# Will this change to a Trainium2 kernel pass its check?

The kernel runs 3 model parts in a row (siglip, confl, internlm) on the 8 cores of one Trainium2 chip. It is written with Tile and Bass and kept as a source tree under src/, which a build step joins into one file. The check builds it, runs it in the instruction-level simulator with the race detector on, and compares the outputs with a reference. The source before the change passes.

## The change

~~~diff
--- a/src/common/plan.py
+++ b/src/common/plan.py
@@ -14,7 +14,7 @@
 def tables():
     yield chain(0, 2176, ("ident", [128, 128], BF), ("sel", [128, 2, 32], BF), ("gsum", [128, 128], F), ("selg", [4, 128], BF), ("perm", [128, 128], BF),
                 ("fold", [128, 32], F), ("ident32", [128, 128], F))
-    yield chain(2176, 11072, ("colS", [128, 18], BF), ("colC", [128, 96], BF), ("vecS", [128, 64], F), ("vecC", [128, 96], F), ("taps", [128, 15], F),
+    yield chain(2176, 11072, ("biasA", [128, 9], BF), ("gainA", [128, 9], F), ("colC", [128, 96], BF), ("vecS", [128, 64], F), ("vecC", [128, 96], F), ("taps", [128, 15], F),
                 ("brow", [4, 8, 288], BF), ("qkvb", [128, 6], F))
     yield chain(11072, 22528, ("xown", [128, 2, 288], F), ("xn0", [128, 288], BF), ("xn1", [128, 288], BF), ("tmp0", [128, 288], F), ("tmp1", [128, 288], F),
                 ("normO", [128, 2, 256], BF), ("hsend0", [128, 288], BF), ("hsend1", [128, 288], BF), ("st", [128, 2, 6], F),
--- a/src/common/sems.py
+++ b/src/common/sems.py
@@ -3,7 +3,7 @@
 con_pool con_dve col_act fin fin1 fin2 res_in vec_in2 vec_in3 n1_dve n1_pe n1_evd n1_act qk_pe qk_dve qk_act v_pe v_act v_dve res_pe res_act
 vec_in cst_dve cst_pool vec_pe vec_dve rot_pe rot_dve rot_act tab_pe tab_dve tab_act
 glu_pe glu_act glu_dve cv_pe cv_dve cv_tr cv_act
-sent kt_pe kt_act il_pe il_dve il_act fold_dve il_fold fold_pe fold_w hand_pe y_dve""".split()
+sent kt_pe kt_act il_pe il_dve il_act fold_dve il_fold fold_pe fold_w fold_k hand_pe y_dve""".split()
 HALVES = ["own_pe", "own_dve"]
 REMOTE = ["gat0", "gat1", "sct00", "sct01", "sct10", "sct11", "conv", "yout0", "yout1", "last", "free"]
 class Sems:
--- a/src/schedule.py
+++ b/src/schedule.py
@@ -22,7 +22,6 @@
     vectors.load(nc.scalar, vs, a["rowS"], s.vec_in)
     splan.load(nc, a, stream, ins)
     consts.make(nc, a, s)
-    entry.residual_load(nc, a, s, ins, nc.scalar.partition_id())
     splan.load_rest(nc, a, stream, ins)
     pid = nc.sync.partition_id()
     cplan.load(nc, a, stream, ins, pid)
@@ -35,7 +34,9 @@
     ps, loaded = a.f32(7, vs.w), (s.vec_in, 16 * len(vs.loads))
     vectors.columns(nc, a, vs, a["rowS"], ps, loaded, s.vec_pe, slice(0, 18))
     nc.scalar.wait_ge(s.vec_pe, 1)
-    nc.scalar.copy(a["colS"][:, :], ps[:, 0:18]).then_inc(s.col_act, 1)
+    nc.scalar.copy(a["biasA"][:, :], ps[:, 0:9])
+    nc.scalar.copy(a["gainA"][:, :], ps[:, 9:18]).then_inc(s.col_act, 1)
+    entry.residual_load(nc, a, s, ins, nc.scalar.partition_id())
     nc.tensor.wait_ge(s.col_act, 1)
     vectors.columns(nc, a, vs, a["rowS"], ps, loaded, s.vec_pe, slice(18, None))
 def later_loads(nc, a, s, stream, ins):
@@ -56,6 +57,7 @@
         vectors.keep(nc, a.f32(7, vs.w), a["vecS"][:, 0 : vs.w], (s.vec_pe, 2), s.vec_dve)
         for eng in (nc.scalar, nc.vector, nc.tensor):
             eng.wait_ge(s.vec_dve, 1)
+    nc.vector.wait_ge(s.col_act, 1)
     siglip.start(nc, a, s, stream, S("b_q"), finish)
     siglip.mixes(nc, a, s, stream)
     nc.tensor.wait_ge(s.at_x, 4)
--- a/src/siglip/layer.py
+++ b/src/siglip/layer.py
@@ -5,22 +5,25 @@
 ACT = mybir.ActivationFunctionType
 def start(nc, a, s, stream, rows, finish):
     qkv.fold(nc, a, s, stream)
-    entry.residual(nc, a, s)
     for pair in range(2):
         for j in range(2):
             entry.statistics(nc, a, 2 * pair + j, stream.at(plan.X0 + 2 * pair + j))
         entry.normalize(nc, a, s, pair)
         if pair == 0:
-            qkv.scale(nc, a, s)
+            qkv.scale(nc, a, s, 0)
         for j in range(2):
             entry.turn(nc, a, s, 2 * pair + j)
             entry.keep(nc, a, s, 2 * pair + j)
         if pair == 0:
+            qkv.scale_k(nc, a, s)
             finish()
             qkv.biases(nc, a, s, rows)
+        else:
+            qkv.scale(nc, a, s, 2)
         qkv.keys(nc, a, s, pair)
     qkv.keep(nc, a, s)
     qkv.values(nc, a, s)
+    entry.residual(nc, a, s)
 def mixes(nc, a, s, stream):
     q = lambda hd, t: a["qT"][0:DH, hd, t * 128 : t * 128 + 128]
     k = lambda hd: a["kT"][0:DH, hd, :]
@@ -33,6 +36,7 @@
     exchange.credit(nc, s, s.free, *(a[n][:] for n in ("recv0", "recv1", "hall0", "hall1")))
     nc.gpsimd.wait_ge(s.free, exchange.ARRIVE)
     nc.vector.wait_ge(s.res_act, 2)
+    nc.tensor.wait_ge(s.res_act, 2)
     vectors.spread(nc, a, (4, 7), a["brow"][:, 2:4, :], a["normS"], (stream.at(plan.GM), stream.at(plan.BM)), (s.tab_pe, 0), (s.tab_act, 0))
     nc.tensor.wait_ge(s.tab_act, 2)
     nc.vector.wait_ge(s.tab_act, 2)
--- a/src/siglip/qkv.py
+++ b/src/siglip/qkv.py
@@ -5,7 +5,7 @@
 ACT = mybir.ActivationFunctionType
 BANKS = (4, 7, 5, 6)
 def fold(nc, a, s, stream):
-    t, w, ps, bias = nc.tensor, a["sw_qkv"], a.f32(4, 6), a["colS"][:, 0:9]
+    t, w, ps, bias = nc.tensor, a["sw_qkv"], a.f32(4, 6), a["biasA"]
     t.wait_ge(s.col_act, 1)
     for i in range(3):
         t.wait_ge(*stream.at(plan.WQ + i))
@@ -14,12 +14,16 @@
             for c in range(K):
                 x = t.matmul(out, w[:, i, c, hd * DH : hd * DH + DH], bias[:, c : c + 1], start=c == 0, stop=c == K - 1, skip_group_check=True)
         x.then_inc(s.fold_pe, 1)
-def scale(nc, a, s):
-    w, gain = a["sw_qkv"], a["colS"][:, 9:18]
-    nc.vector.wait_ge(s.col_act, 1)
-    for i in range(3):
-        nc.vector.wait_ge(s.fold_pe, i + 1)
-        nc.vector.tensor_tensor(w[:, i, :, :], w[:, i, :, :], gain.unsqueeze(2).broadcast_to([128, K, QKV]), ALU.mult).then_inc(s.fold_w, 1)
+def scale(nc, a, s, i):
+    w = a["sw_qkv"][:, i, :, :]
+    nc.vector.wait_ge(s.fold_pe, i + 1)
+    nc.vector.tensor_tensor(w, w, a["gainA"][:, :].unsqueeze(2).broadcast_to([128, K, QKV]), ALU.mult).then_inc(s.fold_w, 1)
+def scale_k(nc, a, s):
+    nc.scalar.wait_ge(s.fold_pe, 2)
+    for c in range(K):
+        w = a["sw_qkv"][:, 1, c, :]
+        x = nc.scalar.activation(w, w, ACT.Copy, scale=a["gainA"][:, c : c + 1])
+    x.then_inc(s.fold_k, 1)
 def biases(nc, a, s, rows):
     nc.vector.wait_ge(s.fold_pe, 3)
     nc.vector.tensor_tensor(a["qkvb"][0:DH, :], a.f32(4, 6)[0:DH, :], rows[0:DH, 0:6], ALU.add).then_inc(s.fold_dve, 1)
@@ -29,10 +33,9 @@
     t.wait_ge(s.n1_evd, 2 * h + 2)
     if not h:
         t.wait_ge(s.fold_dve, 1)
-        t.wait_ge(s.res_act, 2)
     for g in range(4):
         i, hd = g // 2, g % 2
-        t.wait_ge(s.fold_w, i + 1)
+        t.wait_ge(*((s.fold_w, 1), (s.fold_k, 1))[i])
         ps = a.f32(BANKS[g])[0:DH, h * 256 : h * 256 + 256]
         for c in range(K):
             x = t.matmul(ps, w[:, i, c, hd * DH : hd * DH + DH], h1[:, c, h * 256 : h * 256 + 256], start=c == 0, stop=c == K - 1, skip_group_check=True)
@@ -49,7 +52,7 @@
             nc.vector.tensor_scalar(a["qT"][0:DH, hd, :], ps, b, SCALE, ALU.add, ALU.mult).then_inc(s.qk_dve, 1)
 def values(nc, a, s):
     t, h1, w = nc.tensor, a["h1"], a["sw_qkv"]
-    t.wait_ge(s.fold_w, 3)
+    t.wait_ge(s.fold_w, 2)
     for u in range(4):
         ps = a.f32(u, QKV)
         for c in range(K):
~~~

## Review

The diff moves entry.residual_load behind the two column copies in src/schedule.py, the second of which increments col_act, splits colS into biasA and gainA, and moves entry.residual to the end of siglip.start. This look starts from the schedule hunks: in which order do the engines get the loads, the column copies, residual_load and siglip.start, and what else uses bank 7?

~~~text
$ cat -n src/schedule.py | sed -n '1,80p'
1	from concourse import mybir
2	from src.common import consts, outputs, own, plan, vectors
3	from src.common.arena import Arena
4	from src.common.sems import Sems
5	from src.common.stream import Stream
6	from src.common.warm import warm
7	from src.confl import attn, chain, conv, ff, tables
8	from src.confl import plan as cplan
9	from src.confl import qkv as cqkv
10	from src.internlm import keys, mix, scores, spread
11	from src.internlm import plan as iplan
12	from src.internlm import qkv as iqkv
13	from src.siglip import entry
14	from src.siglip import layer as siglip
15	from src.siglip import plan as splan
16	BF = mybir.dt.bfloat16
17	TAIL = "vC0 vC1 hI it1 it2 rot vN snew qb qI sT im isum iP iPb idiag iPT hall1 ident ident32 ics iw_qkv kTc xown recv0 sel selg brow st mv tot nw tmp0 normO gsum y1_0 y1_1"
18	LAST = "vN idiag iPT vC0 vC1 mixI iw_o part0 recv0 perm y1_1 sel y2"
19	LATER = "vC0 vC1 y2 mixI y1_0 hI it1 it2 rot vN snew qb qI sT im isum iP iPb idiag iPT".split()
20	def prologue(nc, a, s, stream, ins, vs, vc, vt):
21	    splan.vectors(vs, ins)
22	    vectors.load(nc.scalar, vs, a["rowS"], s.vec_in)
23	    splan.load(nc, a, stream, ins)
24	    consts.make(nc, a, s)
25	    entry.residual_load(nc, a, s, ins, nc.scalar.partition_id())
26	    splan.load_rest(nc, a, stream, ins)
27	    pid = nc.sync.partition_id()
28	    cplan.load(nc, a, stream, ins, pid)
29	    cplan.vectors(vc, vt, ins, pid)
30	    iplan.vectors(vc, ins)
31	    vectors.load(nc.sync, vt, a["rowT"], s.vec_in3)
32	    vectors.load_columns(nc.sync, vc, a["colC"], s.vec_in2)
33	    iplan.keys(nc, a, stream, ins, 0)
34	    nc.tensor.wait_ge(s.con_dve, 1)
35	    ps, loaded = a.f32(7, vs.w), (s.vec_in, 16 * len(vs.loads))
36	    vectors.columns(nc, a, vs, a["rowS"], ps, loaded, s.vec_pe, slice(0, 18))
37	    nc.scalar.wait_ge(s.vec_pe, 1)
38	    nc.scalar.copy(a["colS"][:, :], ps[:, 0:18]).then_inc(s.col_act, 1)
39	    nc.tensor.wait_ge(s.col_act, 1)
40	    vectors.columns(nc, a, vs, a["rowS"], ps, loaded, s.vec_pe, slice(18, None))
41	def later_loads(nc, a, s, stream, ins):
42	    nc.sync.wait_ge(s.gat[1], 48)
43	    nc.sync.wait_ge(s.vec_pe, 3)
44	    iplan.keys(nc, a, stream, ins, 1)
45	    iplan.weights(nc, a, stream, ins)
46	    iplan.last(nc, a, stream, ins)
47	def blocks(nc, a, s, stream, vs, vc, vt, full):
48	    S, C = (lambda n: a["vecS"][:, vs.col[n] :]), (lambda n: a["vecC"][:, vc.col[n] :])
49	    C1 = lambda n: C(n)[:, 0:1]
50	    key = lambda c: keys.chunk(nc, a, s, stream, c, (4, 7))
51	    got = lambda h, k, row, factor: chain.collect(nc, a, s, h, k, cplan.ROW[row][1], factor, stream.at(cplan.ROW[row][0]))
52	    take = lambda h: chain.handover(nc, a, s, h, 1, 288, stream.at(splan.BD))
53	    go = lambda h, k, n: chain.settle(nc, a, s, h, k, n)
54	    out = lambda h, k: own.launch(nc, a, s, h, k, 256)
55	    def finish():
56	        vectors.keep(nc, a.f32(7, vs.w), a["vecS"][:, 0 : vs.w], (s.vec_pe, 2), s.vec_dve)
57	        for eng in (nc.scalar, nc.vector, nc.tensor):
58	            eng.wait_ge(s.vec_dve, 1)
59	    siglip.start(nc, a, s, stream, S("b_q"), finish)
60	    siglip.mixes(nc, a, s, stream)
61	    nc.tensor.wait_ge(s.at_x, 4)
62	    key(0)
63	    up_bias = a["vecS"][:, vs.col["b_up"] : vs.col["b_up"] + 4], S("b_up_t")
64	    siglip.up(nc, a, s, stream, 0, up_bias, {})
65	    nc.tensor.wait_ge(s.kt_act, 2)
66	    vectors.columns(nc, a, vt, a["rowT"], a.f32(4, 15), (s.vec_in3, 16), s.vec_pe)
67	    vectors.keep(nc, a.f32(4, 15), a["taps"][:, :], (s.vec_pe, 3), s.vec_dve)
68	    vectors.keep(nc, a["colC"][:, 0 : vc.w], a["vecC"][:, 0 : vc.w], (s.vec_in2, 16 * len(vc.loads)), s.vec_dve)
69	    for eng in (nc.scalar, nc.vector, nc.tensor):
70	        eng.wait_ge(s.vec_dve, 3)
71	    tables.expand(nc, a, s, stream, a["taps"])
72	    siglip.down(nc, a, s, stream, 0, {})
73	    tables.turn(nc, a, s, stream)
74	    nc.vector.wait_ge(s.tab_act, 7)
75	    siglip.up(nc, a, s, stream, 1, up_bias, {3: lambda: take(0)})
76	    siglip.down(nc, a, s, stream, 1, {0: lambda: go(0, 1, 0), "last": lambda: out(0, 1)})
77	    up1 = lambda h, hooks: ff.up(nc, a, s, stream, h, "f1", 10 + 4 * h, 2, C("b_f1up"), cplan.F1UP, hooks)
78	    down1 = lambda h, hooks: ff.down(nc, a, s, stream, h, "f1", 10 + 4 * h, (24 + 4 * h, 18 + 4 * h, 6), cplan.F1DOWN, hooks)
79	    up1(0, {2: lambda: take(1)})
80	    down1(0, {0: lambda: go(1, 1, 0), "last": lambda: out(1, 1)})
~~~

Line 25 issues residual_load on the scalar queue before later loads; the change puts it behind line 38 on the same engine, and line 59 is where siglip.start runs. Besides lines 35 to 40, line 56 names bank 7 in finish, and line 50 passes (4, 7) to keys.chunk. This look follows the name entry from the diff: which tiles, engines and semaphores do residual_load, residual, statistics, normalize, turn and keep use?

~~~text
$ cat -n src/siglip/entry.py | sed -n '1,80p'
1	from concourse import bass, mybir
2	from src.common.rsqrt import rsqrt
3	from src.siglip import plan
4	from src.siglip.config import EPS, K, W
5	ALU = mybir.AluOpType
6	CUT = 5
7	def statistics(nc, a, t, loaded):
8	    v, x, st = nc.vector, a["xnat"][:, t, :], a["st1"][:, t, :, :]
9	    v.wait_ge(*loaded)
10	    for i in range(3):
11	        v.bn_stats(st[:, i, :], x[:, i * 384 : i * 384 + 384])
12	    v.drain()
13	    v.bn_aggr(a["mv1"][:, t, :], st)
14	def normalize(nc, a, s, pair):
15	    v, mv, nx = nc.vector, a["mv1"], a["nx1"][:, pair, :]
16	    v.drain()
17	    v.tensor_scalar(nx, mv[:, 2 * pair : 2 * pair + 2, 1], -1.0, -EPS, ALU.mult, ALU.add)
18	    r = rsqrt(v, nx, a["nw1"][:, pair, :, :])
19	    v.drain()
20	    for j in range(2):
21	        t = 2 * pair + j
22	        if pair:
23	            v.wait_ge(s.n1_pe, 2 * j + 2)
24	        v.tensor_scalar(a[f"xn1_{j}"][:, :], a["xnat"][:, t, :], mv[:, t, 0:1], r[:, j : j + 1], ALU.subtract, ALU.mult).then_inc(s.n1_dve, 1)
25	def turn(nc, a, s, t):
26	    p, xn = nc.tensor, a[f"xn1_{t % 2}"][:, :].rearrange("r (p c) -> r c p", c=K)
27	    p.wait_ge(s.n1_dve, t + 1)
28	    for first, last, b, sem in ((0, CUT, 0, s.n1_act), (CUT, K, 2, s.n1_evd)):
29	        if t > 1:
30	            p.wait_ge(sem, t - 1)
31	        for c in range(first, last):
32	            o = (c - first) * 128
33	            i = p.transpose(a.b16(b + t % 2)[:, o : o + 128], xn[:, c, :], a["ident"][:, :])
34	        i.then_inc(s.n1_pe, 1)
35	def keep(nc, a, s, t):
36	    out = a["h1"][:, :, t * 128 : t * 128 + 128]
37	    view = lambda b, n: a.b16(b + t % 2)[:, 0 : n * 128].rearrange("p (c t) -> p c t", c=n)
38	    nc.scalar.wait_ge(s.n1_pe, 2 * t + 1)
39	    nc.scalar.copy(out[:, 0:CUT, :], view(0, CUT)).then_inc(s.n1_act, 1)
40	    nc.vector.wait_ge(s.n1_pe, 2 * t + 2)
41	    nc.vector.tensor_copy(out[:, CUT:K, :], view(2, K - CUT)).then_inc(s.n1_evd, 1)
42	def residual_load(nc, a, s, ins, pid):
43	    for t in range(4):
44	        nc.scalar.dma_start(out=a["x64"][16 * t : 16 * t + 16, :], in_=ins["siglip_x"][bass.ds(pid * 16 + 128 * t, 16), :]).then_inc(s.res_in, 16)
45	def residual(nc, a, s):
46	    nc.tensor.wait_ge(s.res_in, 64)
47	    for h in range(2):
48	        ps, r = a.f32(5 + h, W), slice(32 * h, 32 * h + 32)
49	        for g in range(4):
50	            i = nc.tensor.matmul(ps[32 * g : 32 * g + 32, :], a["ident"][r, r], a["x64"][r, W * g : W * g + W], start=True, stop=True, skip_group_check=True)
51	        i.then_inc(s.res_pe, 1)
52	        nc.scalar.wait_ge(s.res_pe, h + 1)
53	        nc.scalar.copy(a["xown"][:, h, 0:W], ps).then_inc(s.res_act, 1)
~~~

Lines 45 to 53 show that residual writes PSUM banks 5 and 6 on the tensor engine with a wait for res_in only, and the scalar engine copies them to xown. BANKS in the diff is (4, 7, 5, 6), so the moved residual may overwrite projections in banks 5 and 6. This look follows qkv.keep and values from the diff: who reads those banks, and does values wait for the reads?

~~~text
$ cat -n src/siglip/qkv.py | sed -n '1,80p'
1	from concourse import mybir
2	from src.siglip import plan
3	from src.siglip.config import DH, HEADS, K, QKV, SCALE
4	ALU = mybir.AluOpType
5	ACT = mybir.ActivationFunctionType
6	BANKS = (4, 7, 5, 6)
7	def fold(nc, a, s, stream):
8	    t, w, ps, bias = nc.tensor, a["sw_qkv"], a.f32(4, 6), a["colS"][:, 0:9]
9	    t.wait_ge(s.col_act, 1)
10	    for i in range(3):
11	        t.wait_ge(*stream.at(plan.WQ + i))
12	        for hd in range(HEADS):
13	            out = ps[0:DH, 2 * i + hd : 2 * i + hd + 1]
14	            for c in range(K):
15	                x = t.matmul(out, w[:, i, c, hd * DH : hd * DH + DH], bias[:, c : c + 1], start=c == 0, stop=c == K - 1, skip_group_check=True)
16	        x.then_inc(s.fold_pe, 1)
17	def scale(nc, a, s):
18	    w, gain = a["sw_qkv"], a["colS"][:, 9:18]
19	    nc.vector.wait_ge(s.col_act, 1)
20	    for i in range(3):
21	        nc.vector.wait_ge(s.fold_pe, i + 1)
22	        nc.vector.tensor_tensor(w[:, i, :, :], w[:, i, :, :], gain.unsqueeze(2).broadcast_to([128, K, QKV]), ALU.mult).then_inc(s.fold_w, 1)
23	def biases(nc, a, s, rows):
24	    nc.vector.wait_ge(s.fold_pe, 3)
25	    nc.vector.tensor_tensor(a["qkvb"][0:DH, :], a.f32(4, 6)[0:DH, :], rows[0:DH, 0:6], ALU.add).then_inc(s.fold_dve, 1)
26	def keys(nc, a, s, h):
27	    t, h1, w = nc.tensor, a["h1"], a["sw_qkv"]
28	    t.wait_ge(s.n1_act, 2 * h + 2)
29	    t.wait_ge(s.n1_evd, 2 * h + 2)
30	    if not h:
31	        t.wait_ge(s.fold_dve, 1)
32	        t.wait_ge(s.res_act, 2)
33	    for g in range(4):
34	        i, hd = g // 2, g % 2
35	        t.wait_ge(s.fold_w, i + 1)
36	        ps = a.f32(BANKS[g])[0:DH, h * 256 : h * 256 + 256]
37	        for c in range(K):
38	            x = t.matmul(ps, w[:, i, c, hd * DH : hd * DH + DH], h1[:, c, h * 256 : h * 256 + 256], start=c == 0, stop=c == K - 1, skip_group_check=True)
39	        x.then_inc(s.qk_pe, 1)
40	def keep(nc, a, s):
41	    for g in range(4):
42	        i, hd = g // 2, g % 2
43	        ps, b = a.f32(BANKS[g])[0:DH, :], a["qkvb"][0:DH, g : g + 1]
44	        if i:
45	            nc.scalar.wait_ge(s.qk_pe, 5 + g)
46	            nc.scalar.activation(a["kT"][0:DH, hd, :], ps, ACT.Identity, bias=b).then_inc(s.qk_act, 1)
47	        else:
48	            nc.vector.wait_ge(s.qk_pe, 5 + g)
49	            nc.vector.tensor_scalar(a["qT"][0:DH, hd, :], ps, b, SCALE, ALU.add, ALU.mult).then_inc(s.qk_dve, 1)
50	def values(nc, a, s):
51	    t, h1, w = nc.tensor, a["h1"], a["sw_qkv"]
52	    t.wait_ge(s.fold_w, 3)
53	    for u in range(4):
54	        ps = a.f32(u, QKV)
55	        for c in range(K):
56	            x = t.matmul(ps, h1[:, c, u * 128 : u * 128 + 128], w[:, 2, c, :], start=c == 0, stop=c == K - 1)
57	        x.then_inc(s.v_pe, 1)
58	        eng, sem = ((nc.scalar, s.v_act), (nc.vector, s.v_dve))[u % 2]
59	        eng.wait_ge(s.v_pe, u + 1)
60	        (eng.tensor_copy if u % 2 else eng.copy)(a["V"][:, u, 0:QKV], ps).then_inc(sem, 1)
~~~

Lines 44 to 46 show the scalar engine reading banks 5 and 6 for kT, and lines 50 to 60 hold no tensor wait on qk_act, so residual after values is a suspected data race. Other hazards: biasA and gainA placement, x64 lifetime after the later load, fold_k counts, queue order. This look follows the plan.py hunk: where do gainA, x64 and xown lie, and with which neighbours?

~~~text
$ cat -n src/common/plan.py | sed -n '1,75p'
1	from concourse import mybir
2	BF, F = mybir.dt.bfloat16, mybir.dt.float32
3	SLAB = 208896
4	def chain(o, end, *items):
5	    out = {}
6	    for name, shape, dtype in items:
7	        n = 4 if dtype == F else 2
8	        for s in shape[1:]:
9	            n *= s
10	        out[name] = (o, shape, dtype)
11	        o += -(-n // 32) * 32
12	    assert o <= end, (items[0][0], o, end)
13	    return out
14	def tables():
15	    yield chain(0, 2176, ("ident", [128, 128], BF), ("sel", [128, 2, 32], BF), ("gsum", [128, 128], F), ("selg", [4, 128], BF), ("perm", [128, 128], BF),
16	                ("fold", [128, 32], F), ("ident32", [128, 128], F))
17	    yield chain(2176, 11072, ("colS", [128, 18], BF), ("colC", [128, 96], BF), ("vecS", [128, 64], F), ("vecC", [128, 96], F), ("taps", [128, 15], F),
18	                ("brow", [4, 8, 288], BF), ("qkvb", [128, 6], F))
19	    yield chain(11072, 22528, ("xown", [128, 2, 288], F), ("xn0", [128, 288], BF), ("xn1", [128, 288], BF), ("tmp0", [128, 288], F), ("tmp1", [128, 288], F),
20	                ("normO", [128, 2, 256], BF), ("hsend0", [128, 288], BF), ("hsend1", [128, 288], BF), ("st", [128, 2, 6], F),
21	                ("mv", [128, 2, 2], F), ("tot", [128, 2, 4], F), ("nw", [128, 2, 2, 4], F), ("y0_0", [128, 288], BF), ("y0_1", [128, 288], BF), ("y1_0", [128, 256], BF), ("y1_1", [128, 256], BF), ("y2", [128, 256], BF))
22	    yield chain(22528, 55296, ("hall0", [128, 8, 288], BF), ("hall1", [128, 8, 288], BF), ("part0", [128, 2, 1152], BF), ("part1", [128, 2, 1152], BF),
23	                ("recv0", [128, 2, 1152], BF), ("recv1", [128, 2, 1152], BF), ("hid0", [128, 5, 256], BF), ("hid1", [128, 5, 256], BF))
24	    yield chain(22528, 50176, ("h1", [128, 9, 512], BF), ("xnat", [128, 4, 1152], BF), ("xn1_0", [128, 1152], BF), ("xn1_1", [128, 1152], BF),
25	                ("st1", [128, 4, 3, 6], F), ("mv1", [128, 4, 2], F), ("nx1", [128, 2, 2], F), ("nw1", [128, 2, 2, 2], F), ("x64", [64, 1152], BF))
26	    yield chain(55296, 67776, ("qT", [128, 2, 512], BF), ("kT", [128, 2, 512], BF), ("V", [128, 4, 144], BF), ("P", [128, 3, 512], BF),
27	                ("PT", [128, 2, 512], BF), ("mixT", [128, 2, 512], BF), ("sm", [128, 4, 4], F))
28	    yield chain(67776, 86272, ("cs", [128, 2, 4, 32], BF), ("cexp", [128, 8, 128], BF), ("cosT", [128, 512], BF), ("sinT", [128, 512], BF), ("swap", [128, 128], BF),
29	                ("diag", [128, 15, 128], BF), ("uT", [128, 526], BF), ("qraw", [128, 512], BF), ("kraw", [128, 512], BF), ("vraw", [128, 2, 256], BF), ("rt", [128, 2, 256], F),
30	                ("sig", [128, 2, 256], F), ("cst", [128, 4, 6], F), ("cmv", [128, 4, 2], F), ("csq", [128, 2, 4], F), ("ctot", [128, 2, 4], F), ("cstall", [128, 8, 8], F), ("cn", [128, 4, 128], BF))
31	    yield chain(67776, 86272, ("hI", [128, 8, 128], BF), ("it1", [128, 384], F), ("it2", [128, 384], F), ("rot", [128, 384], F), ("vN", [128, 128], BF),
32	                ("snew", [128, 2], F), ("qb", [128, 256], BF), ("qI", [128, 128, 2], BF), ("sT", [128, 256], F), ("im", [128, 4], F), ("isum", [128, 8], F),
33	                ("iP", [128, 2, 128], F), ("iPb", [128, 2, 128], BF), ("idiag", [128, 2, 128], BF), ("iPT", [128, 128, 2], BF), ("mixI", [128, 256], BF))
34	    yield chain(77536, 86272, ("rowL", [4, 10, 256], BF))
35	    yield chain(94880, 128480, ("sw_qkv", [128, 3, 9, 144], BF), ("sw_o", [72, 2, 1152], BF), ("sw_up", [128, 9, 538], BF), ("sw_down", [128, 5, 1152], BF))
36	    yield chain(86272, 102656, ("vC0", [128, 64, 128], BF))
37	    yield chain(102656, 110848, ("iw_o", [128, 2, 2048], BF))
38	    yield chain(112096, 128480, ("vC1", [128, 64, 128], BF))
39	    yield chain(128480, 175584, ("cw_f1up", [128, 8, 512], BF), ("cw_f1down", [128, 4, 1024], BF), ("cw_qkv", [128, 3, 8, 128], BF), ("cw_o", [128, 1, 1024], BF),
40	                ("cw_pw1", [128, 2, 8, 128], BF), ("cw_pw2", [128, 1, 1024], BF), ("cw_f2up", [128, 8, 512], BF), ("cw_f2down", [128, 4, 1024], BF))
41	    yield chain(128480, 144864, ("iw_qkv", [128, 16, 512], BF))
42	    yield chain(175584, SLAB, ("kTc", [128, 128, 128], BF), ("ics", [128, 2, 64], BF))
43	    yield chain(55296, 67776, ("rowS", [1, 5632], BF))
44	    yield chain(191968, 208352, ("rowT", [1, 1920], BF))
45	    yield chain(86272, 94880, ("normS", [128, 2, 288], BF), ("normL", [128, 8, 256], BF))
~~~

Lines 17 and 18 with line 11 leave biasA and gainA 32-byte aligned in a chain with spare room, so placement is sound. Lines 24 and 25 place x64 in the second chain from 22528, at bytes 45952 to 48256, inside the range of recv1 in the first chain (lines 22 and 23, bytes 45568 to 50176). This look follows the layer.py hunk: what stands between values, residual and the credit for recv1, and which tensor waits precede the next use of banks 5 and 6?

~~~text
$ cat -n src/siglip/layer.py | sed -n '1,75p'
1	from concourse import mybir
2	from src.common import attention, exchange, mlp, own, vectors
3	from src.siglip import entry, plan, qkv
4	from src.siglip.config import D, DH, EPS, FF, K, W
5	ACT = mybir.ActivationFunctionType
6	def start(nc, a, s, stream, rows, finish):
7	    qkv.fold(nc, a, s, stream)
8	    entry.residual(nc, a, s)
9	    for pair in range(2):
10	        for j in range(2):
11	            entry.statistics(nc, a, 2 * pair + j, stream.at(plan.X0 + 2 * pair + j))
12	        entry.normalize(nc, a, s, pair)
13	        if pair == 0:
14	            qkv.scale(nc, a, s)
15	        for j in range(2):
16	            entry.turn(nc, a, s, 2 * pair + j)
17	            entry.keep(nc, a, s, 2 * pair + j)
18	        if pair == 0:
19	            finish()
20	            qkv.biases(nc, a, s, rows)
21	        qkv.keys(nc, a, s, pair)
22	    qkv.keep(nc, a, s)
23	    qkv.values(nc, a, s)
24	def mixes(nc, a, s, stream):
25	    q = lambda hd, t: a["qT"][0:DH, hd, t * 128 : t * 128 + 128]
26	    k = lambda hd: a["kT"][0:DH, hd, :]
27	    v = lambda c, hd: a["V"][:, c, hd * DH : hd * DH + DH]
28	    mix = lambda hd, h: a["mixT"][0:DH, hd, h * 256 : h * 256 + 256]
29	    bias = lambda hd: a["qkvb"][0:DH, 4 + hd : 5 + hd]
30	    for sem in (s.qk_dve, s.qk_act, s.v_act, s.v_dve):
31	        nc.tensor.wait_ge(sem, 2)
32	    nc.gpsimd.wait_ge(s.v_pe, 4)
33	    exchange.credit(nc, s, s.free, *(a[n][:] for n in ("recv0", "recv1", "hall0", "hall1")))
34	    nc.gpsimd.wait_ge(s.free, exchange.ARRIVE)
35	    nc.vector.wait_ge(s.res_act, 2)
36	    vectors.spread(nc, a, (4, 7), a["brow"][:, 2:4, :], a["normS"], (stream.at(plan.GM), stream.at(plan.BM)), (s.tab_pe, 0), (s.tab_act, 0))
37	    nc.tensor.wait_ge(s.tab_act, 2)
38	    nc.vector.wait_ge(s.tab_act, 2)
39	    hooks = {5: lambda: project(nc, a, s, stream, 0, {}), 8: lambda: collect(nc, a, s, stream, 0)}
40	    attention.run(nc, a, s, 0, q, k, v, mix, bias, DH, 0, hooks)
41	    project(nc, a, s, stream, 1, {0: lambda: settle(nc, a, s, 0), "last": lambda: own.launch(nc, a, s, 0, 0, W)})
42	    collect(nc, a, s, stream, 1)
43	    settle(nc, a, s, 1)
44	    own.launch(nc, a, s, 1, 0, W)
45	def project(nc, a, s, stream, h, hooks):
46	    lhs = lambda m, u: a["mixT"][0:DH, m, h * 256 + u * 128 : h * 256 + u * 128 + 128]
47	    ready = [(s.at_x, 2 * h + 1), (s.at_x, 2 * h + 2)]
48	    mlp.down(nc, a, s, h, (6 * h, 3 * h, 3 * h), D, lhs, [DH, DH], a["sw_o"], ready, stream.at(plan.WO), True, hooks)
49	def settle(nc, a, s, h):
50	    own.average(nc, a, s, h, 0)
51	    own.normalize(nc, a, s, h, 0, W, EPS, a["normS"][:, 0, :], a["normS"][:, 1, :])
52	def up(nc, a, s, stream, h, bias, hooks):
53	    cols = a["sw_up"][:, :, 0:512].rearrange("p c (q m) -> p c m q", m=4)
54	    w = lambda c, m: cols[:, c, m, :] if m < 4 else a["sw_up"][:, c, 512:538]
55	    mlp.up(nc, a, s, h, 5 * h, K, w, FF, ACT.Gelu_apprx_tanh, lambda m: bias[0][:, m : m + 1] if m < 4 else bias[1][:, 0:1], 1, stream.at(plan.UP), hooks)
56	def down(nc, a, s, stream, h, hooks):
57	    lhs = lambda m, u: a[f"hid{h}"][0 : FF[m], m, u * 128 : u * 128 + 128]
58	    ready = [(s.up_act, 5 * h + m + 1) for m in range(5)]
59	    nc.tensor.wait_ge(*stream.at(plan.DOWN_T))
60	    mlp.down(nc, a, s, h, (12 + 6 * h, 6 + 6 * h, 6), D, lhs, FF, a["sw_down"], ready, stream.at(plan.DOWN), False, hooks)
61	def collect(nc, a, s, stream, h):
62	    own.total(nc, a, s, h, 0, W, a["brow"][:, 0, 0:W], stream.at(plan.BO))
63	    own.update(nc, a, s, h, 0, W)
~~~

Lines 30 to 35 place the tensor waits for qk_act and v_act in mixes, after start, so nothing on the tensor engine stands between values and the moved residual; the gpsimd credit at lines 32 and 33 follows a wait for v_pe. This look goes to lib for the detector: does it judge by semaphore order or by simulated time, and does it cover PSUM?

~~~text
$ grep -rnE '[Rr]ace.?[Dd]etect|happens.before|vector.clock|detect_race' lib/concourse
(library or docs, not printed)
~~~

The hits named lib/concourse/race_detector.pyi as the detector's stub, with a class from line 112, but did not show whether it judges by order or by time. This look searches docs: does a race page say how two accesses count as ordered, and whether PSUM is covered?

~~~text
$ grep -rnE 'race detect|[Rr]aces? .*(order|PSUM|semaphore|time)|data race' docs
(library or docs, not printed)
~~~

The PSUM page, docs/trainium-docs/memories/02-psum.md line 206, says unordered accesses by two engines to one bank and quadrant are reported whatever their bytes. This look goes back to the names of both sides in the diff: where in src are qk_act, res_act, res_pe and res_in incremented or waited, and does any tensor wait precede residual?

~~~text
$ grep -rnE 'qk_act|res_act|res_pe|res_in|colS|x64|fold_w|s\.free|def (f32|b16)|tile_critical' src
src/schedule.py:38:    nc.scalar.copy(a["colS"][:, :], ps[:, 0:18]).then_inc(s.col_act, 1)
src/schedule.py:149:    with tc.tile_critical(name="blocks", done={(s.fin, 1): a.listed(None, range(8), LATER) + [full[0][:, :]]}):
src/schedule.py:157:    with tc.tile_critical(name="tail", done={(s.fin1, 1): a.listed(TAIL, (0, 1, 2, 3, 4, 5)) + [full[1][:, :]]}):
src/schedule.py:163:    with tc.tile_critical(name="last", done={(s.fin2, 1): a.listed(LAST, (0, 1, 2, 3, 5, 6)) + [full[2][:, :]]}):
src/common/arena.py:24:    def f32(self, i, n=512):
src/common/arena.py:26:    def b16(self, i, n=1024):
src/common/plan.py:17:    yield chain(2176, 11072, ("colS", [128, 18], BF), ("colC", [128, 96], BF), ("vecS", [128, 64], F), ("vecC", [128, 96], F), ("taps", [128, 15], F),
src/common/plan.py:25:                ("st1", [128, 4, 3, 6], F), ("mv1", [128, 4, 2], F), ("nx1", [128, 2, 2], F), ("nw1", [128, 2, 2, 2], F), ("x64", [64, 1152], BF))
src/common/sems.py:3:con_pool con_dve col_act fin fin1 fin2 res_in vec_in2 vec_in3 n1_dve n1_pe n1_evd n1_act qk_pe qk_dve qk_act v_pe v_act v_dve res_pe res_act
src/common/sems.py:6:sent kt_pe kt_act il_pe il_dve il_act fold_dve il_fold fold_pe fold_w hand_pe y_dve""".split()
src/siglip/layer.py:30:    for sem in (s.qk_dve, s.qk_act, s.v_act, s.v_dve):
src/siglip/layer.py:33:    exchange.credit(nc, s, s.free, *(a[n][:] for n in ("recv0", "recv1", "hall0", "hall1")))
src/siglip/layer.py:34:    nc.gpsimd.wait_ge(s.free, exchange.ARRIVE)
src/siglip/layer.py:35:    nc.vector.wait_ge(s.res_act, 2)
src/siglip/qkv.py:8:    t, w, ps, bias = nc.tensor, a["sw_qkv"], a.f32(4, 6), a["colS"][:, 0:9]
src/siglip/qkv.py:18:    w, gain = a["sw_qkv"], a["colS"][:, 9:18]
src/siglip/qkv.py:22:        nc.vector.tensor_tensor(w[:, i, :, :], w[:, i, :, :], gain.unsqueeze(2).broadcast_to([128, K, QKV]), ALU.mult).then_inc(s.fold_w, 1)
src/siglip/qkv.py:32:        t.wait_ge(s.res_act, 2)
src/siglip/qkv.py:35:        t.wait_ge(s.fold_w, i + 1)
src/siglip/qkv.py:46:            nc.scalar.activation(a["kT"][0:DH, hd, :], ps, ACT.Identity, bias=b).then_inc(s.qk_act, 1)
src/siglip/qkv.py:52:    t.wait_ge(s.fold_w, 3)
src/siglip/entry.py:44:        nc.scalar.dma_start(out=a["x64"][16 * t : 16 * t + 16, :], in_=ins["siglip_x"][bass.ds(pid * 16 + 128 * t, 16), :]).then_inc(s.res_in, 16)
src/siglip/entry.py:46:    nc.tensor.wait_ge(s.res_in, 64)
src/siglip/entry.py:50:            i = nc.tensor.matmul(ps[32 * g : 32 * g + 32, :], a["ident"][r, r], a["x64"][r, W * g : W * g + W], start=True, stop=True, skip_group_check=True)
src/siglip/entry.py:51:        i.then_inc(s.res_pe, 1)
src/siglip/entry.py:52:        nc.scalar.wait_ge(s.res_pe, h + 1)
src/siglip/entry.py:53:        nc.scalar.copy(a["xown"][:, h, 0:W], ps).then_inc(s.res_act, 1)
~~~

The grep over src shows the waits for qk_act at layer.py line 30 alone, after start, and no tensor wait for it before residual. The f32 definition is at arena.py line 24. This look reads it: does f32(5) in residual return the same physical PSUM bank as f32(BANKS[g]) in qkv.keep, without any wait added?

~~~text
$ cat -n src/common/arena.py | sed -n '1,50p'
1	import math
2	from concourse import mybir
3	BF16, F32 = mybir.dt.bfloat16, mybir.dt.float32
4	SIZE = {BF16: 2, F32: 4}
5	BANKS = 8
6	class Arena:
7	    def __init__(self, nc, nbytes):
8	        self.nc = nc
9	        slab = nc.alloc_sbuf_tensor("arena", [128, nbytes], mybir.dt.uint8)
10	        self.base, self.nbytes = nc.lookup_mloc(slab).addr, nbytes
11	        self.t = {}
12	        self.bank = [nc.alloc_psum_tensor(f"bank{i}", [128, 512], F32) for i in range(BANKS)]
13	    def place(self, table):
14	        for name, (offset, shape, dtype) in table.items():
15	            need = math.prod(shape[1:]) * SIZE[dtype]
16	            assert offset % 32 == 0 and offset + need <= self.nbytes, (name, offset, need)
17	            assert name not in self.t, name
18	            self.t[name] = self.nc.alloc_sbuf_tensor_at(name, shape, dtype, offset=self.base + offset)
19	    def listed(self, names, banks, without=()):
20	        names = [n for n in self.t if n not in without] if names is None else names.split()
21	        return [self.t[n][(slice(None),) * len(self.t[n].shape)] for n in names] + [self.bank[b][:, :] for b in banks]
22	    def __getitem__(self, name):
23	        return self.t[name]
24	    def f32(self, i, n=512):
25	        return self.bank[i][:, 0:n]
26	    def b16(self, i, n=1024):
27	        return self.bank[i][:, :].bitcast(BF16)[:, 0:n]
~~~

Line 33 of layer.py gives the credit for recv1 after a wait for v_pe, and residual reads x64 after values under the change. This look follows exchange.credit, named there: what does credit wait for, and which waits stand in front of the sends into recv0 and recv1 in src?

~~~text
$ grep -rnE 'def credit|def (send|launch|scatter)|ARRIVE|recv[01]|recv\{|sct' src
src/schedule.py:17:TAIL = "vC0 vC1 hI it1 it2 rot vN snew qb qI sT im isum iP iPb idiag iPT hall1 ident ident32 ics iw_qkv kTc xown recv0 sel selg brow st mv tot nw tmp0 normO gsum y1_0 y1_1"
src/schedule.py:18:LAST = "vN idiag iPT vC0 vC1 mixI iw_o part0 recv0 perm y1_1 sel y2"
src/internlm/mix.py:2:from src.common.exchange import ARRIVE
src/internlm/mix.py:31:    exchange.scatter(nc, s, flat(a["recv0"]).unsqueeze(1), part.unsqueeze(1), s.sct[0][0])
src/internlm/mix.py:35:    t, ps, recv = nc.tensor, a.f32(6, 256), flat(a["recv0"])
src/internlm/mix.py:37:    t.wait_ge(s.sct[0][0], ARRIVE * arrived)
src/internlm/spread.py:23:def launch(nc, a, s):
src/internlm/qkv.py:3:from src.common.exchange import ARRIVE
src/internlm/qkv.py:18:    v.wait_ge(s.gat[1], ARRIVE * arrived)
src/internlm/qkv.py:19:    nc.scalar.wait_ge(s.gat[1], ARRIVE * arrived)
src/common/outputs.py:1:def send(nc, s, full, src, h, sem):
src/common/outputs.py:7:def send_blocks(nc, s, full, src, sem):
src/common/mlp.py:3:from src.common.exchange import ARRIVE
src/common/mlp.py:7:    t.wait_ge(s.gat[h], ARRIVE * arrived)
src/common/mlp.py:44:            exchange.scatter(nc, s, a[f"recv{h}"][:, u : u + 1, 0:D], part[:, u : u + 1, 0:D], s.sct[h][u])
src/common/plan.py:23:                ("recv0", [128, 2, 1152], BF), ("recv1", [128, 2, 1152], BF), ("hid0", [128, 5, 256], BF), ("hid1", [128, 5, 256], BF))
src/common/own.py:3:from src.common.exchange import ARRIVE
src/common/own.py:8:    t, ps, recv, sel = nc.tensor, a.f32(BANK + h, W), a[f"recv{h}"], a["sel"]
src/common/own.py:14:        t.wait_ge(s.sct[h][u], ARRIVE * (k + 1))
src/common/own.py:49:def launch(nc, a, s, h, k, W):
src/common/exchange.py:1:ARRIVE = 16
src/common/exchange.py:4:def scatter(nc, s, out, src, sem):
src/common/exchange.py:6:def credit(nc, s, sem, *bufs):
src/common/exchange.py:8:    assert i.ins.remote_sem_inc() == ARRIVE, i.ins.remote_sem_inc()
src/common/sems.py:8:REMOTE = ["gat0", "gat1", "sct00", "sct01", "sct10", "sct11", "conv", "yout0", "yout1", "last", "free"]
src/common/sems.py:17:        self.gat, self.sct = (self.gat0, self.gat1), ((self.sct00, self.sct01), (self.sct10, self.sct11))
src/confl/conv.py:3:from src.common.exchange import ARRIVE
src/confl/conv.py:14:    t.wait_ge(s.gat[h], ARRIVE * arrived)
src/confl/conv.py:45:    v.wait_ge(s.conv, ARRIVE)
src/confl/qkv.py:3:from src.common.exchange import ARRIVE
src/confl/qkv.py:12:    t.wait_ge(s.gat[h], ARRIVE * arrived)
src/siglip/layer.py:33:    exchange.credit(nc, s, s.free, *(a[n][:] for n in ("recv0", "recv1", "hall0", "hall1")))
src/siglip/layer.py:34:    nc.gpsimd.wait_ge(s.free, exchange.ARRIVE)
~~~

Arena lines 12 and 24 show one physical bank per number and no added wait, so residual and keep share banks 5 and 6; the credit grep showed the credit's callers but not its waits. The diff's scale_k gives ACT.Copy a tile as scale: do the source lines of src show the same form in use elsewhere?

~~~text
$ grep -rnE 'ACT\.Copy|activation\(.*scale=' src
src/internlm/scores.py:31:        sc.activation(a["iP"][:, g, :], v[:, g, :], ACT.Exp, bias=m[:, 2 + g : 3 + g], scale=SCALE, accum_out=t[:, g : g + 1])
src/internlm/scores.py:32:        x = sc.activation(t[:, 2 + g : 3 + g], sn[:, g : g + 1], ACT.Exp, bias=m[:, 2 + g : 3 + g], scale=SCALE)
src/confl/conv.py:62:            nc.scalar.activation(a["mixT"][:, 0, h * 256 : h * 256 + 256], a.b16(5 + h, 256), ACT.Silu, bias=vec("b_dw"), scale=vec("g_dw")).then_inc(s.cv_act, 1)
~~~

No ACT.Copy stands in the unchanged src; conv.py line 62 gives a scale from vec, with Silu. The form in scale_k is therefore not closed by src. This look goes to the library file bass.py: does the activation call refuse Copy with a per-partition scale?

~~~text
$ grep -rnE 'ActivationFunctionType\.Copy|Copy.*(scale|bias)|scale.*\bAP\b|assert.*scale' lib/concourse/bass.py
(library or docs, not printed)
~~~

The hits showed no refusal of Copy, though the rest of that code was not read. Still open: the waits inside exchange.credit and the scatter order, for x64 inside recv1. Established: the moved residual lacks a wait for the scalar reads of banks 5 and 6. Does the detector report that pair?

## Verdict

1. The change moves entry.residual behind qkv.values, moves residual_load behind col_act, splits colS, and puts the K scaling on the scalar engine.
2. Placement: plan.py lines 11, 12 and 17 keep biasA and gainA 32-byte aligned with room to spare. Whether activation takes Copy with gainA as scale was not settled.
3. fold_k: scale_k waits for fold_pe 2 and keys waits for fold_k 1. Two scale calls give fold_w 2, which values awaits. This closes the weight scaling.
4. Banks 5 and 6: BANKS gives them to the kT projections. The scalar engine reads them at qkv.py line 46 and increments qk_act. Residual writes the same banks with tensor matmuls (entry.py lines 48 to 50; arena.py line 24 adds no wait).
5. Before, residual preceded keys, and keys waited for res_act 2. Now the tensor engine passes only fold_w 2 in values and res_in 64 in residual. The wait for qk_act, layer.py line 30, comes later. The new res_act wait is later too. Simulated time likely keeps the accesses apart, but no semaphore orders them, and 02-psum.md line 206 says such bank accesses are reported.
6. Second risk, open: x64 lies inside recv1, and the credit waits for v_pe 4 only, which precedes the residual reads; scatter order was not read.
7. Step 5 weighs most: a data race.

Forecast: data race.

## The check

~~~text
tile_stack_siglip_confl_internlm.py: 37 modules, 1316 lines
E   concourse.bass_interp.WorkerRaceCondition: Worker process crashed during simulation: 1 (exit code 1), 2 (exit code 1), 3 (exit code 1), 4 (exit code 1), 5 (exit code 1), 6 (exit code 1), 7 (exit code 1), 8 (exit code 1)
E   Worker 1 raised bass_rust.PsumBankConflict: PSUM bank conflict (core 0): PE WRITE(bank5) and the earlier Activation READ(bank5) both use PSUM bank 5, partitions 0-31, and nothing orders them: the earlier instruction is Activation instruction #27 and engine PE is only synchronized with Activation instructions through #26. Two engines may not access one 2048-byte PSUM bank within the same 32-partition quadrant at the same time, reads included and whether or not their bytes overlap (here partitions 0-71 on Activation and 0-31 on PE): the bank is one single-ported RAM per partition and the hardware does not arbitrate. On trn2 the NEFF runs to completion and NRT reports TRAINIUM_NC_ERROR_TYPE_PSUM_COLLISION (NRT_EXEC_COMPLETED_WITH_ERR, code 1004), a colliding read can return corrupted data and a colliding Activation or DVE write is mostly dropped; measured for every pairing of a PE write, an Activation read or write and a DVE read or write in one block, clean across quadrants and across banks. Order the two with a semaphore wait, or put them on different banks. (neuron-cc's scheduler
E   Prior Instruction I-692 : ACT Activation wait:S[qk_pe]>=7 out=[dt.bfloat16@timed_kernel/kT_144_set:[[1024, 72], [1, 512]]] in=[dt.float32@bank5_set:[[512, 72], [1, 512]], dt.float32@timed_kernel/qkvb_108_set+2:[[6, 72], [1, 1]], 1, 0] func=ActivationFunctionType.Identity  update:S[qk_act]++1 layer=timed_kernel
E   Current Instruction I-741 :  PE Matmult wait:S[res_in]>=64 out=[dt.float32@bank5_set:[[512, 32], [1, 288]]] in=[dt.bfloat16@timed_kernel/x64_142_set:[[1152, 32], [1, 288]], dt.bfloat16@timed_kernel/ident_94_set:[[128, 32], [1, 32]]] start_tensor_calc=True stop_tensor_calc=True tile_size=(32, 32) tile_position=(0, 0)  layer=timed_kernel
E   Prior READ AP: PhysicalAccessPattern(ap=[[512, 72], [1, 512]], offset=0, dtype=dt.float32, dynamic_ap_info=None, memref='bank5', memsetref='bank5_set', shape_register=None, bass_ap=None)
E   Current WRITE AP: PhysicalAccessPattern(ap=[[512, 32], [1, 288]], offset=0, dtype=dt.float32, dynamic_ap_info=None, memref='bank5', memsetref='bank5_set', shape_register=None, bass_ap=None)
E   Prior Instruction Traceback:
E     File "test_sim_stack_siglip_confl_internlm.py", line 1161, in test_tile_stack_siglip_confl_internlm
E       _rtest()
E     File "test_sim_stack_siglip_confl_internlm.py", line 867, in test_tile_stack_siglip_confl_internlm
E       _ret = tile_stack_siglip_confl_internlm_kernel(tc, ins, outs)
E     File "src/main.py:6, in tile_stack_siglip_confl_internlm_kernel
E       schedule__run(tc, ins, outs)
E     File "src/schedule.py:154, in schedule__run
E       schedule__blocks(nc, a, s, stream, vs, vc, vt, full)
E     File "src/schedule.py:61, in schedule__blocks
E       siglip_layer__start(nc, a, s, stream, S("b_q"), finish)
E     File "src/siglip/layer.py:24, in siglip_layer__start
E       siglip_qkv__keep(nc, a, s)
E     File "src/siglip/qkv.py:49, in siglip_qkv__keep
E       nc.scalar.activation(a["kT"][0:siglip_config__DH, hd, :], ps, siglip_qkv__ACT.Identity, bias=b).then_inc(s.qk_act, 1)
E   Current Instruction Traceback:
E     File "test_sim_stack_siglip_confl_internlm.py", line 1161, in test_tile_stack_siglip_confl_internlm
E       _rtest()
E     File "test_sim_stack_siglip_confl_internlm.py", line 867, in test_tile_stack_siglip_confl_internlm
E       _ret = tile_stack_siglip_confl_internlm_kernel(tc, ins, outs)
E     File "src/main.py:6, in tile_stack_siglip_confl_internlm_kernel
E       schedule__run(tc, ins, outs)
E     File "src/schedule.py:154, in schedule__run
E       schedule__blocks(nc, a, s, stream, vs, vc, vt, full)
E     File "src/schedule.py:61, in schedule__blocks
E       siglip_layer__start(nc, a, s, stream, S("b_q"), finish)
E     File "src/siglip/layer.py:26, in siglip_layer__start
E       siglip_entry__residual(nc, a, s)
E     File "src/siglip/entry.py:50, in siglip_entry__residual
E       i = nc.tensor.matmul(ps[32 * g : 32 * g + 32, :], a["ident"][r, r], a["x64"][r, siglip_config__W * g : siglip_config__W * g + siglip_config__W], start=True, stop=True, skip_group_check=True)
E   (The other workers' errors are in this exception's `raised`, and on stderr.)
1 failed
~~~

## Finding the cause

The check names the predicted pair: a PE write of bank 5 by residual after an Activation read by keep, with no order. The credit and scatter order for x64 inside recv1 stays open. This look follows mlp.py line 44: which waits stand before the scatter into recv1?

~~~text
$ cat -n src/common/mlp.py | sed -n '1,60p'
1	from concourse import mybir
2	from src.common import exchange, tokens
3	from src.common.exchange import ARRIVE
4	ACT = mybir.ActivationFunctionType
5	def up(nc, a, s, h, n, K, w, sizes, func, bias, arrived, loaded, hooks):
6	    t, hall, hid = nc.tensor, a[f"hall{h}"], a[f"hid{h}"]
7	    t.wait_ge(s.gat[h], ARRIVE * arrived)
8	    t.wait_ge(*loaded)
9	    for m, rows in enumerate(sizes):
10	        ps = a.f32((n + m) % 2, 256)
11	        if n + m > 1:
12	            t.wait_ge(s.up_act, n + m - 1)
13	        for c in range(K):
14	            i = t.matmul(ps[0:rows, :], w(c, m), tokens.half(hall, c), start=c == 0, stop=c == K - 1)
15	        i.then_inc(s.up_pe, 1)
16	        nc.scalar.wait_ge(s.up_pe, n + m + 1)
17	        nc.scalar.activation(hid[0:rows, m, :], ps[0:rows, :], func, bias=bias(m)[0:rows, 0:1]).then_inc(s.up_act, 1)
18	        hooks.get(m, lambda: None)()
19	def pieces(D):
20	    return [(u, lo, min(512, D - lo)) for u in range(2) for lo in range(0, D, 512)]
21	def down(nc, a, s, h, n, D, lhs, sizes, w, ready, loaded, both, hooks):
22	    t, part, count = nc.tensor, a[f"part{h}"], len(pieces(D)) // 2
23	    t.wait_ge(*loaded)
24	    t.wait_ge(s.dn_act, n[1])
25	    t.wait_ge(s.dn_dve, n[2])
26	    for q, (u, lo, cols) in enumerate(pieces(D)):
27	        ps, dve = a.f32(2 + q % 2, cols), both and q % 2
28	        if q > 1:
29	            t.wait_ge(*((s.dn_dve, n[2] + q // 2) if dve else (s.dn_act, n[1] + (q // 2 if both else q - 1))))
30	        for m, rows in enumerate(sizes):
31	            if q == 0 or (u == 1 and lo == 0):
32	                t.wait_ge(*ready[m] if q == 0 else ready[-1])
33	            i = t.matmul(ps, lhs(m, u), w[0:rows, m, lo : lo + cols], start=m == 0, stop=m == len(sizes) - 1)
34	        i.then_inc(s.dn_pe, 1)
35	        eng = nc.vector if dve else nc.scalar
36	        eng.wait_ge(s.dn_pe, n[0] + q + 1)
37	        out = part[:, u, lo : lo + cols]
38	        (eng.tensor_copy(out, ps) if dve else eng.copy(out, ps)).then_inc(s.dn_dve if dve else s.dn_act, 1)
39	        hooks.get(q, lambda: None)()
40	        if q % count == count - 1:
41	            u and hooks.get("last", lambda: None)()
42	            nc.gpsimd.wait_ge(s.dn_act, n[1] + (q // 2 if both else q) + 1)
43	            nc.gpsimd.wait_ge(s.dn_dve, n[2] + ((q + 1) // 2 if both else 0))
44	            exchange.scatter(nc, s, a[f"recv{h}"][:, u : u + 1, 0:D], part[:, u : u + 1, 0:D], s.sct[h][u])
~~~

The earlier grep named scatter and credit in exchange.py at lines 4 and 6. Of their bodies the grep showed the assert of credit at line 8, not lines 5 and 7. Which engine issues the credit and the scatter, and does either of them carry a wait of its own?

~~~text
$ cat -n src/common/exchange.py | sed -n '1,40p'
1	ARRIVE = 16
2	def gather(nc, s, out, src, sem):
3	    return nc.gpsimd.remote_dma_broadcast_einops(out, src, remote_sem=sem, local_sem=s.sent, repeat="R p f -> S p R f")
4	def scatter(nc, s, out, src, sem):
5	    return nc.gpsimd.remote_dma_broadcast_einops(out, src, remote_sem=sem, local_sem=s.sent, rearrange="R (S i) u f -> S (R i) u f")
6	def credit(nc, s, sem, *bufs):
7	    i = nc.gpsimd.remote_sem_update_broadcast(sem, s.sent, release=list(bufs))
8	    assert i.ins.remote_sem_inc() == ARRIVE, i.ins.remote_sem_inc()
~~~

One consumer of recv0 and recv1 is own.py, where the grep placed a wait for sct at line 14 (mix.py reads recv0 too). The grep did not show which engine sends next or what collect waits for. Does work for half 1 on one core depend on arrivals for half 0 from every other core?

~~~text
$ cat -n src/common/own.py | sed -n '1,60p'
1	from concourse import mybir
2	from src.common import exchange
3	from src.common.exchange import ARRIVE
4	from src.common.rsqrt import rsqrt
5	ALU = mybir.AluOpType
6	BANK = 5
7	def total(nc, a, s, h, k, W, bias, *loaded):
8	    t, ps, recv, sel = nc.tensor, a.f32(BANK + h, W), a[f"recv{h}"], a["sel"]
9	    t.wait_ge(s.own_dve[h], 2 * k)
10	    for load in loaded:
11	        t.wait_ge(*load)
12	    t.matmul(ps[:, :], a["selg"][:, :], bias, start=True, stop=False, skip_group_check=True)
13	    for u in range(2):
14	        t.wait_ge(s.sct[h][u], ARRIVE * (k + 1))
15	        for g in range(4):
16	            i = t.matmul(ps[32 * g : 32 * g + 32, :], sel[:, u, :], recv[:, u, g * W : g * W + W], start=False, stop=u == 1, skip_group_check=True)
17	    i.then_inc(s.own_pe[h], 1)
18	def update(nc, a, s, h, k, W, factor=1.0):
19	    v, x = nc.vector, a["xown"][:, h, 0:W]
20	    v.wait_ge(s.own_pe[h], 2 * k + 1)
21	    v.scalar_tensor_tensor(x, a.f32(BANK + h, W), factor, x, ALU.mult, ALU.add)
22	    v.drain()
23	    rows(nc, a, s, h, W)
24	def rows(nc, a, s, h, W):
25	    v, st, mv = nc.vector, a["st"][:, h, :], a["mv"][:, h, :]
26	    v.bn_stats(st, a["xown"][:, h, 0:W])
27	    v.drain()
28	    v.bn_aggr(mv, st)
29	    v.drain()
30	    v.scalar_tensor_tensor(mv[:, 1:2], mv[:, 0:1], mv[:, 0:1], mv[:, 1:2], ALU.mult, ALU.add).then_inc(s.own_dve[h], 1)
31	def average(nc, a, s, h, k):
32	    nc.tensor.wait_ge(s.own_dve[h], 2 * k + 1)
33	    nc.tensor.matmul(a.f32(BANK + h, 2), a["gsum"][:, :], a["mv"][:, h, :], start=True, stop=True).then_inc(s.own_pe[h], 1)
34	def moments(nc, a, s, h, k, eps):
35	    v, ps, tot = nc.vector, a.f32(BANK + h, 2), a["tot"][:, h, :]
36	    v.wait_ge(s.own_pe[h], 2 * k + 2)
37	    v.tensor_scalar(tot[:, 1:2], ps[:, 1:2], eps, None, ALU.add)
38	    v.drain()
39	    v.scalar_tensor_tensor(tot[:, 2:3], ps[:, 0:1], ps[:, 0:1], tot[:, 1:2], ALU.mult, ALU.subtract)
40	    return ps[:, 0:1], rsqrt(v, tot[:, 2:3], a["nw"][:, h, :, 0:1])
41	def normalize(nc, a, s, h, k, W, eps, gain, bias):
42	    v, xn, tmp, K = nc.vector, a[f"xn{h}"][:, 0:W], a[f"tmp{h}"][:, 0:W], W // 32
43	    mean, r = moments(nc, a, s, h, k, eps)
44	    v.scalar_tensor_tensor(tmp, a["xown"][:, h, 0:W], mean, gain, ALU.subtract, ALU.mult)
45	    v.drain()
46	    v.scalar_tensor_tensor(xn, tmp, r, bias, ALU.mult, ALU.add)
47	    v.drain()
48	    v.transpose(a[f"hsend{h}"][:, 0:W].rearrange("p (c t) -> p c t", c=K), xn.rearrange("p (q c) -> p c q", c=K)).then_inc(s.own_dve[h], 1)
49	def launch(nc, a, s, h, k, W):
50	    nc.gpsimd.wait_ge(s.own_dve[h], 2 * k + 2)
51	    exchange.gather(nc, s, a[f"hall{h}"][:, :, 0:W], a[f"hsend{h}"][:, 0:W], s.gat[h])
~~~

The listing of exchange.py shows no wait_ge in scatter or credit; sends of half 1 follow total for half 0 on the tensor engine, which waits for both sct semaphores of half 0, if the hooks run in the printed order. The credit names recv1 in release. This look asks: does release demand that earlier accesses to the bytes be ordered before the credit?

~~~text
$ grep -rnE 'release=|release:|`release`' lib/concourse/bass.py
(nothing)
~~~

The definition of remote_sem_update_broadcast may sit in another file of lib. Where is that name defined or described?

~~~text
$ grep -rnE 'remote_sem_update_broadcast|releas(e|ed|ing) (buf|AP|byte|tensor)|on_release|release_aps' lib/concourse
(library or docs, not printed)
~~~

The second grep pointed to lib/concourse/bass_core_rust.pyi line 332 as the stub of remote_sem_update_broadcast; the first printed nothing. This look reads the stub: what does release mean for the bytes of recv1 on the releasing core, and must its readers be ordered before the credit?

~~~text
$ cat -n lib/concourse/bass_core_rust.pyi | sed -n '325,400p'
(library or docs, not printed)
~~~

The stub lists release as a sequence of buffers but those lines did not show how the detector treats their readers, so that question stays unanswered. x64 lies inside the released recv1, so the patch orders that read too. The patch adds a tensor wait for each bank's scalar read and lets the credit await residual. Does the check accept both orders?

The message names a PE write of bank 5 from residual (entry.py line 50) after the Activation read of bank 5 from keep (the kT activation, semaphore qk_act), with no order. The change moved entry.residual from before keys to after values and dropped the res_act wait in keys. The tensor engine then passes only fold_w and res_in before it writes banks 5 and 6; its qk_act wait stands later, in mixes. In keep, g 2 reads bank 5 and gives qk_act 1, and g 3 reads bank 6 and gives qk_act 2. The same move puts the reads of x64 behind the point the credit waits for: the credit of recv1, which covers x64's bytes, awaits v_pe 4, reached before residual reads x64. Awaiting res_pe 2 instead includes v_pe 4, since both come from the tensor engine in that order.

~~~diff
--- a/src/siglip/entry.py
+++ b/src/siglip/entry.py
@@ -46,6 +46,7 @@
     nc.tensor.wait_ge(s.res_in, 64)
     for h in range(2):
         ps, r = a.f32(5 + h, W), slice(32 * h, 32 * h + 32)
+        nc.tensor.wait_ge(s.qk_act, h + 1)
         for g in range(4):
             i = nc.tensor.matmul(ps[32 * g : 32 * g + 32, :], a["ident"][r, r], a["x64"][r, W * g : W * g + W], start=True, stop=True, skip_group_check=True)
         i.then_inc(s.res_pe, 1)
--- a/src/siglip/layer.py
+++ b/src/siglip/layer.py
@@ -32,7 +32,7 @@
     bias = lambda hd: a["qkvb"][0:DH, 4 + hd : 5 + hd]
     for sem in (s.qk_dve, s.qk_act, s.v_act, s.v_dve):
         nc.tensor.wait_ge(sem, 2)
-    nc.gpsimd.wait_ge(s.v_pe, 4)
+    nc.gpsimd.wait_ge(s.res_pe, 2)
     exchange.credit(nc, s, s.free, *(a[n][:] for n in ("recv0", "recv1", "hall0", "hall1")))
     nc.gpsimd.wait_ge(s.free, exchange.ARRIVE)
     nc.vector.wait_ge(s.res_act, 2)
~~~

The check likely passes: residual writes bank 5 after qk_act 1 and bank 6 after qk_act 2, and the credit follows res_pe 2. No wait cycle is likely, because the scalar engine performs both kT activations before the residual copies.

~~~text
tile_stack_siglip_confl_internlm.py: 37 modules, 1317 lines
Relative error of output 0 in the simulator: 3.627e-03
Relative error of output 1 in the simulator: 4.877e-03
Relative error of output 2 in the simulator: 6.304e-03
1 passed
~~~

The fix was run again with one part left out at a time (lines of the changed kernel):
- src/siglip/entry.py:49: needed; without it: E   concourse.bass_interp.WorkerRaceCondition: Worker process crashed during simulation: 1 (exit code 1), 2 (exit code 1), 3 (exit code 1), 4 (exit code 1), 5 (exit code 1), 6 (exit code 1), 7 (exit c
- src/siglip/layer.py:35: not needed, the check passes without it.

What is left of the fix, which passes:

~~~diff
--- a/src/siglip/entry.py
+++ b/src/siglip/entry.py
@@ -46,6 +46,7 @@
     nc.tensor.wait_ge(s.res_in, 64)
     for h in range(2):
         ps, r = a.f32(5 + h, W), slice(32 * h, 32 * h + 32)
+        nc.tensor.wait_ge(s.qk_act, h + 1)
         for g in range(4):
             i = nc.tensor.matmul(ps[32 * g : 32 * g + 32, :], a["ident"][r, r], a["x64"][r, W * g : W * g + W], start=True, stop=True, skip_group_check=True)
         i.then_inc(s.res_pe, 1)
~~~

## Why

The change moves entry.residual in src/siglip/layer.py from before qkv.keys to after qkv.values. There the tensor engine rewrites PSUM banks 5 and 6, which the scalar engine reads for kT in qkv.keep, incrementing qk_act. The tensor engine's qk_act wait stood later, in mixes, and the check raised PsumBankConflict on bank 5; bank 6 was not isolated. With the wait for qk_act, h + 1, in src/siglip/entry.py as the only repair the check passed; without it, the res_pe wait alone failed with WorkerRaceCondition. In these runs, where residual and the kT projections share banks 5 and 6, the versions that passed had the tensor engine wait for the scalar engine's reads before the second user wrote (res_act before the change, qk_act after), and the versions without such a wait failed.

Read before the verdict: src/schedule.py:1-80, src/siglip/entry.py:1-80, src/siglip/qkv.py:1-80, src/common/plan.py:1-75, src/siglip/layer.py:1-75, src/common/arena.py:1-50.
